# Will this change to a Trainium2 kernel pass its check?

The kernel runs 3 model parts in a row (tinyllama, hgrn, minicpm2) on the 8 cores of one Trainium2 chip. It is written with Tile and Bass and kept as a source tree under src/, which a build step joins into one file. The check builds it, runs it in the instruction-level simulator with the race detector on, and compares the outputs with a reference. The source before the change passes.

## The change

~~~diff
--- a/src/hgrn/mlp.py
+++ b/src/hgrn/mlp.py
@@ -4,19 +4,22 @@
 from src.hgrn.config import D, KT, OWNERS
 def row(cx, whole):
     return norm.gathered_row(cx, cx["sums_allxg2" + whole.name][:OWNERS], whole.groups, D, "row4", (7,), whole.name)
-def up(cx, part, whole, ring, early=False):
+def up(cx, part, whole, ring, early=0):
     x = cx["xg2_all" + whole.name]
     tokens = within(part, whole)
     hid = cx.tile("hid2", [128, 4, part.n], BF16, part.name)
     ktiles = [(k, x[:, k // 2, (k % 2) * whole.n + tokens.start : (k % 2) * whole.n + tokens.stop]) for k in range(KT)]
+    waiting = []
     for i in range(4):
         ps = cx.bank([128, 2, part.n], F32, ring)
         for side, at in enumerate((i * 128, 512 + i * 128)):
             last = matmul.accumulate(cx, [(ps[:, side], lambda k, at=at: cx.stream.ktile("wgu2", k, "wgu2_rest")[:, at : at + 128])], ktiles)
-        if early and i == 0:
-            yield last
-        glu.gated_pair(cx, ps[:], cx["row4" + whole.name][:, tokens], hid[:, i, :])
-        yield
+        waiting.append((i, ps))
+        if i >= early:
+            for j, ps in waiting:
+                glu.gated_pair(cx, ps[:], cx["row4" + whole.name][:, tokens], hid[:, j, :])
+            waiting = []
+        yield last
 def down(cx, part, ring):
     nc, hid, n = cx.nc, cx["hid2" + part.name], part.n
     out = cx.tile("part2", [128, 8, 2, n], BF16, part.name)
--- a/src/minicpm2/mlp.py
+++ b/src/minicpm2/mlp.py
@@ -8,8 +8,8 @@
     gate, lift = (cx.bank([SEQS, HIDDEN], F32, (n,)) for n in (4, 5))
     for k in range(KT):
         for ps, at in ((gate, 0), (lift, HIDDEN)):
-            nc.tensor.matmul(ps[:], lhsT=h[:, k // 2, k % 2, :], rhs=cx.stream.ktile("wgu3", k)[:, at : at + HIDDEN], start=k == 0, stop=k == KT - 1)
-        yield
+            last = nc.tensor.matmul(ps[:], lhsT=h[:, k // 2, k % 2, :], rhs=cx.stream.ktile("wgu3", k)[:, at : at + HIDDEN], start=k == 0, stop=k == KT - 1)
+        yield last
     side, hid = cx.tile("side3", [SEQS, HIDDEN], BF16), cx.tile("hid3", [SEQS, HIDDEN], BF16)
     nc.scalar.activation(out=side[:], in_=gate[:], func=ACT.Silu, scale=scale[:])
     nc.vector.scalar_tensor_tensor(out=hid[:], in0=lift[:], scalar=scale[:], in1=side[:], op0=ALU.mult, op1=ALU.mult)
--- a/src/schedule.py
+++ b/src/schedule.py
@@ -88,7 +88,7 @@
     cx.spare = (2, 3)
     some(turning, 6)
     go(projected)
-    summed, up, scale = finish1.reduce(cx, B, 6), mlp2.up(cx, A, A, (0, 1, 4, 5), early=True), mlp2.row(cx, A)
+    summed, up, scale = finish1.reduce(cx, B, 6), mlp2.up(cx, A, A, (0, 1, 4, 5), early=1), mlp2.row(cx, A)
     some(summed, 1)
     some(scale, 1)
     some(up, 1)
@@ -104,7 +104,6 @@
     some(up, 2)
     projected, down = project2.run(cx, TAIL, B, 6), mlp2.down(cx, A, ANY)
     some(projected, 2)
-    some(up, 1)
     go(projected, sent, up, finish1.store(cx, A, 5))
     tail = mlp2.few(cx, TAIL, TAIL, mlp2.row(cx, TAIL), (0, 1))
     cx.stream.hold(some(tail, 1))
@@ -114,23 +113,24 @@
     some(projected, 1)
     return projected, down
 def minicpm2(cx, projected, down):
-    body = (unit for stage in (mlp2.up(cx, BODY, BODY, (4, 5, 6), early=True), mlp2.down(cx, BODY, (4, 5, 6))) for unit in stage)
+    body = (unit for stage in (mlp2.up(cx, BODY, BODY, (4, 5, 6), early=2), mlp2.down(cx, BODY, (4, 5, 6))) for unit in stage)
     scale, asking, scored = mlp2.row(cx, BODY), qkv3.run(cx), scores.run(cx)
     go(projected)
     cx.stream.hold(some(asking, 1))
-    cx.stream.feed("wgu3", "wd3")
+    cx.stream.feed("wgu3")
     go(down, finish1.store(cx, B, 2), asking)
     some(scored, 1)
     some(scale, 1)
-    some(body, 1)
-    go(scale)
-    some(body, 1)
-    go(scored, mix.run(cx))
-    some(body, 5)
+    some(body, 2)
+    go(scale, scored, mix.run(cx))
+    some(body, 2)
     go(project3.run(cx))
     go(body, finish2.reduce(cx, A, A, 1), finish2.store(cx, A, 2))
     matmul.keep_warm(cx, 1024, 3)
-    go(mlp3.up(cx), mlp3.down(cx))
+    raised = mlp3.up(cx)
+    cx.stream.hold(some(raised, 1))
+    cx.stream.feed("wd3")
+    go(raised, mlp3.down(cx))
     last = finish3.run(cx)
     some(last, 1)
     go(finish2.reduce(cx, BODY, BODY, 3), finish2.store(cx, B, 2), last)
~~~

## Review

The change alters src/hgrn/mlp.py, src/minicpm2/mlp.py and src/schedule.py: gating is deferred behind later matmuls, and the feed of wd3 moves behind a hold. What order does src/schedule.py give to the units around these lines?

~~~text
$ cat -n src/schedule.py | sed -n '1,80p'
1	from concourse import bass, mybir
2	from src.common import arena, consts, matmul, vectors
3	from src.common.chunks import A, B, BODY, TAIL
4	from src.common.ctx import BF16, F32, Ctx
5	from src.common.exchange import Exchange
6	from src.common.stream import Stream
7	from src.common.weave import run as go, some
8	from src.tinyllama import plan as p1, inputs, qkv as qkv1, attention, project as project1, mlp as mlp1, finish as finish1
9	from src.hgrn import plan as p2, gates, scan, project as project2, mlp as mlp2, finish as finish2
10	from src.minicpm2 import plan as p3, cache, qkv as qkv3, scores, mix, project as project3, mlp as mlp3, finish as finish3
11	LOADS = p1.LOADS + p2.LOADS + p3.LOADS
12	BUFFERS = consts.BUFFERS + p1.BUFFERS + p2.BUFFERS + p3.BUFFERS + [b for load in LOADS for b in load.buffers()]
13	EXCHANGES = p1.EXCHANGES | p2.EXCHANGES | p3.EXCHANGES
14	GROUPS = (
15	    ("mixA", "mixB", "xg1A", "xg1B", "xg1 sums A", "xg1 sums B"),
16	    ("part1A", "y0gA", "y0g sums A"),
17	    ("zA", "part1B", "xg2A", "xg2 sums A", "y0gB", "y0g sums B"),
18	    ("zT", "xg2T", "xg2 sums T", "zD", "y0A", "part2T", "x3", "xg2D", "xg2 sums D", "part2A", "y0B"),
19	    ("m", "x4", "part2D", "y1A", "y2", "y1B"),
20	)
21	ORDERED = {getattr(mybir.EngineType, e) for e in ("PE", "Activation", "DVE", "Pool", "SP")}
22	ANY = tuple(range(7))
23	def run(tc, ins, outs):
24	    places = arena.solve(BUFFERS)
25	    with tc.tile_pool(name="arena", bufs=1) as sbuf, tc.psum_pool(name="banks", bufs=1) as psum:
26	        cx = Ctx(tc, dict(ins), outs, sbuf, psum, places)
27	        owned = bass.ds((cx.pid % 6) * 256, 256)
28	        for name in ("hgrn_w_o", "minicpm2_w_o"):
29	            cx.ins[name + "_own"] = cx.ins[name][:, owned]
30	        cx.stream = Stream(cx, LOADS)
31	        with tc.manual_schedule(engines=ORDERED):
32	            start(cx)
33	            minicpm2(cx, *hgrn(cx, tinyllama(cx)))
34	            cx.exchange.finish()
35	def start(cx):
36	    consts.warm(cx)
37	    consts.identity(cx, "ident", BF16)
38	    consts.identity(cx, "ident32", F32)
39	    inputs.load_angles(cx)
40	    inputs.load(cx)
41	    cx.stream.feed("wo1")
42	    cx.stream.feed("wgu1", count=10)
43	    inputs.load_own(cx)
44	    vectors.load(cx)
45	    cx.stream.feed("wgu1")
46	    cx.exchange = Exchange(cx, [[(name, EXCHANGES[name]) for name in group] for group in GROUPS])
47	def tinyllama(cx):
48	    qkv1.run(cx)
49	    consts.build(cx)
50	    attention.run(cx, {1: lambda: attention.send(cx, A), 2: lambda: attention.send(cx, B)})
51	    vectors.turn(cx)
52	    gates.prepare(cx)
53	    p1.join_ends(cx)
54	    first, second = project1.run(cx, A, 0), project1.run(cx, B, 1)
55	    some(first, 1)
56	    some(second, 1)
57	    go(first, second)
58	    up, scale = mlp1.up_by_rows(cx, A), mlp1.row(cx, A)
59	    cx.stream.hold(some(up, 1))
60	    cx.stream.feed("wd1", "wg2", "wp2", "wgu2", "k_past")
61	    some(up, 6)
62	    some(scale, 1)
63	    some(up, 3)
64	    go(scale)
65	    some(up, 4)
66	    scale, down = mlp1.row(cx, B), mlp1.down(cx, A, ANY)
67	    some(scale, 1)
68	    go(up)
69	    up = mlp1.up(cx, B, early=True)
70	    some(up, 1)
71	    go(scale)
72	    some(up, 2)
73	    go(down)
74	    return up
75	def hgrn(cx, up):
76	    summed = finish1.reduce(cx, A, 6)
77	    some(up, 2)
78	    some(summed, 1)
79	    some(up, 1)
80	    go(summed)
~~~

Those lines show the order up to the hgrn stage, where cx.stream.hold takes what some returns, and imports some and go from src.common.weave; they do not show their bodies. What order of units does the rest of src/schedule.py give in hgrn and minicpm2?

~~~text
$ cat -n src/schedule.py | sed -n '80,145p'
80	    go(summed)
81	    go(up)
82	    cx.stream.feed("wgu2_rest")
83	    p2.join_ends(cx)
84	    go(gates.run(cx, A, (0, 1, 2, 3, 4)), scan.run(cx, A, [A]))
85	    down, projected = mlp1.down(cx, B, ANY), project2.run(cx, A, A, 6)
86	    go(down)
87	    turning = cache.turn(cx, lambda: cx.spare)
88	    cx.spare = (2, 3)
89	    some(turning, 6)
90	    go(projected)
91	    summed, up, scale = finish1.reduce(cx, B, 6), mlp2.up(cx, A, A, (0, 1, 4, 5), early=True), mlp2.row(cx, A)
92	    some(summed, 1)
93	    some(scale, 1)
94	    some(up, 1)
95	    go(summed, scale)
96	    some(up, 1)
97	    gated = gates.run(cx, B, (0, 1, 2, 3, 4))
98	    cx.stream.hold(some(gated, 1))
99	    cx.stream.feed("wd2", "wq3")
100	    go(gated)
101	    sent = scan.run(cx, B, [TAIL, BODY])
102	    some(sent, 1)
103	    qkv3.prepare(cx)
104	    some(up, 2)
105	    projected, down = project2.run(cx, TAIL, B, 6), mlp2.down(cx, A, ANY)
106	    some(projected, 2)
107	    some(up, 1)
108	    go(projected, sent, up, finish1.store(cx, A, 5))
109	    tail = mlp2.few(cx, TAIL, TAIL, mlp2.row(cx, TAIL), (0, 1))
110	    cx.stream.hold(some(tail, 1))
111	    cx.stream.feed("v_past", "wp3")
112	    go(tail, turning, finish2.reduce(cx, TAIL, TAIL, 6))
113	    projected = project2.run(cx, BODY, B, 5)
114	    some(projected, 1)
115	    return projected, down
116	def minicpm2(cx, projected, down):
117	    body = (unit for stage in (mlp2.up(cx, BODY, BODY, (4, 5, 6), early=True), mlp2.down(cx, BODY, (4, 5, 6))) for unit in stage)
118	    scale, asking, scored = mlp2.row(cx, BODY), qkv3.run(cx), scores.run(cx)
119	    go(projected)
120	    cx.stream.hold(some(asking, 1))
121	    cx.stream.feed("wgu3", "wd3")
122	    go(down, finish1.store(cx, B, 2), asking)
123	    some(scored, 1)
124	    some(scale, 1)
125	    some(body, 1)
126	    go(scale)
127	    some(body, 1)
128	    go(scored, mix.run(cx))
129	    some(body, 5)
130	    go(project3.run(cx))
131	    go(body, finish2.reduce(cx, A, A, 1), finish2.store(cx, A, 2))
132	    matmul.keep_warm(cx, 1024, 3)
133	    go(mlp3.up(cx), mlp3.down(cx))
134	    last = finish3.run(cx)
135	    some(last, 1)
136	    go(finish2.reduce(cx, BODY, BODY, 3), finish2.store(cx, B, 2), last)
~~~

The first lines of src/schedule.py import Stream from src.common.stream and leave open what hold and feed do with the returned instruction. How do hold, feed and ktile in src/common/stream.py order the weight loads?

~~~text
$ cat -n src/common/stream.py | sed -n '1,80p'
1	from concourse import mybir
2	from src.common.ctx import BF16
3	RING = 4
4	class Load:
5	    def __init__(self, name, first, last, pieces):
6	        self.name, self.first, self.last, self.pieces = name, first, last, pieces
7	    def buffers(self):
8	        out = []
9	        for i, (shape, *_) in enumerate(self.pieces):
10	            size = 2
11	            for n in shape[1:]:
12	                size *= n
13	            out.append((f"{self.name}.{i}", size, self.first, self.last))
14	        return out
15	class Stream:
16	    def __init__(self, cx, loads):
17	        self.cx, self.turn, self.gate = cx, 0, None
18	        self.loads = {load.name: load for load in loads}
19	        self.arrived = {load.name: [] for load in loads}
20	        self.ring = [cx.tc.alloc_semaphore(f"weights{i}") for i in range(RING)]
21	    def feed(self, *names, count=None):
22	        for name in names:
23	            todo = self.loads[name].pieces[len(self.arrived[name]) :]
24	            for shape, fill, *prepare in todo[:count]:
25	                self._start(name, shape, fill, *prepare)
26	    def hold(self, instruction):
27	        self.gate = instruction
28	    def _start(self, name, shape, fill, prepare=None):
29	        cx, semaphore = self.cx, self.ring[self.turn % RING]
30	        self.turn += 1
31	        tile = cx.tile(f"{name}.{len(self.arrived[name])}", shape, BF16)
32	        parts = fill(cx.ins, tile)
33	        if prepare is not None:
34	            prepare(cx.nc, tile)
35	        with cx.tc.tile_critical(name="load", done={(semaphore, 16 * len(parts)): [tile]}):
36	            section = cx.tc.active_crit_inst
37	            for dst, src in parts:
38	                cx.nc.sync.dma_start(out=dst, in_=src).then_inc(semaphore, 16)
39	        if self.gate is not None:
40	            how = mybir.DependencyInfo(mybir.DependencyClass.Sync, mybir.DependencyReason.DATA)
41	            cx.tc.add_manual_dep(section, self.gate.ins.name, how, reason="weights held for an exchange")
42	            self.gate = None
43	        self.arrived[name].append(tile)
44	    def ktile(self, name, k, *more):
45	        for tile in [tile for load in (name, *more) for tile in self.arrived[load]]:
46	            if k < tile.shape[1]:
47	                return tile[:, k, :]
48	            k -= tile.shape[1]
49	        raise IndexError((name, k))
50	def by_ktiles(count, columns, chunk, parts):
51	    def piece(k, n):
52	        def fill(ins, t):
53	            out = []
54	            for at, src in parts(ins):
55	                src = src.rearrange("(kt p) n -> p kt n", p=128)[:, k : k + n]
56	                out.append((t[:, :, at : at + src.shape[2]], src))
57	            return out
58	        return [128, n, columns], fill
59	    return [piece(k, min(chunk, count - k)) for k in range(0, count, chunk)]
~~~

The first lines of src/schedule.py import run as go and some from src.common.weave without showing them. What do these two return and how do they interleave several generators?

~~~text
$ cat -n src/common/weave.py | sed -n '1,60p'
1	def run(*stages):
2	    for stage in stages:
3	        for _ in stage:
4	            pass
5	def some(stage, units):
6	    out = None
7	    for _ in range(units):
8	        out = next(stage, None)
9	    return out
~~~

src/common/weave.py shows that some returns the value of the last next call and go drains stages in turn; src/common/stream.py shows that hold gates the next piece on an instruction, and it places tiles through cx.tile, whose definition was not shown. With gating deferred, PSUM banks stay live longer. How does src/common/ctx.py place tiles and banks?

~~~text
$ cat -n src/common/ctx.py | sed -n '1,80p'
1	from concourse import mybir
2	BF16, F32, I32 = mybir.dt.bfloat16, mybir.dt.float32, mybir.dt.int32
3	ALU, ACT = mybir.AluOpType, mybir.ActivationFunctionType
4	BANK = 2048
5	class Ctx:
6	    def __init__(self, tc, ins, outs, sbuf, psum, places):
7	        self.tc, self.nc, self.ins, self.outs = tc, tc.nc, ins, outs
8	        self.sbuf, self.psum, self.places = sbuf, psum, places
9	        self.live, self.turns = {}, {}
10	        self.pid = self.nc.sync.partition_id()
11	    def tile(self, name, shape, dtype, chunk=""):
12	        place = name + chunk if name + chunk in self.places else name
13	        offset, step, slots = self.places[place]
14	        turn = self.turns.get(place, 0)
15	        self.turns[place] = turn + 1
16	        size = 2 if dtype == BF16 else 4
17	        for n in shape[1:]:
18	            size *= n
19	        assert size <= step, f"{name}: {size} bytes in a buffer of {step}"
20	        t = self.sbuf.tile(list(shape), dtype, offset=offset + (turn % slots) * step, name=f"{name}{turn}")
21	        self.live[name + chunk] = t
22	        return t
23	    def __getitem__(self, name):
24	        return self.live[name]
25	    def bank(self, shape, dtype, ring):
26	        turn = self.turns.get(ring, 0)
27	        self.turns[ring] = turn + 1
28	        return self.psum.tile(list(shape), dtype, offset=ring[turn % len(ring)] * BANK, name=f"bank{ring[turn % len(ring)]}")
~~~

src/schedule.py shows mlp3.up and mlp3.down drained together after matmul.keep_warm. What does src/minicpm2/mlp.py read from wgu3 and wd3, and which banks does it use?

~~~text
$ cat -n src/minicpm2/mlp.py | sed -n '1,50p'
1	from src.common import transpose
2	from src.common.ctx import ACT, ALU, BF16, F32
3	from src.minicpm2.config import DEPTH, HIDDEN, KT, SEQS
4	from src.minicpm2.qkv import gained
5	def up(cx):
6	    nc = cx.nc
7	    h, scale = gained(cx, cx["x4_all"], "minicpm2_g_m", "h4")
8	    gate, lift = (cx.bank([SEQS, HIDDEN], F32, (n,)) for n in (4, 5))
9	    for k in range(KT):
10	        for ps, at in ((gate, 0), (lift, HIDDEN)):
11	            nc.tensor.matmul(ps[:], lhsT=h[:, k // 2, k % 2, :], rhs=cx.stream.ktile("wgu3", k)[:, at : at + HIDDEN], start=k == 0, stop=k == KT - 1)
12	        yield
13	    side, hid = cx.tile("side3", [SEQS, HIDDEN], BF16), cx.tile("hid3", [SEQS, HIDDEN], BF16)
14	    nc.scalar.activation(out=side[:], in_=gate[:], func=ACT.Silu, scale=scale[:])
15	    nc.vector.scalar_tensor_tensor(out=hid[:], in0=lift[:], scalar=scale[:], in1=side[:], op0=ALU.mult, op1=ALU.mult)
16	    ps = cx.bank([120, 4, SEQS], BF16, (6,))
17	    for k in range(4):
18	        transpose.to_bank(cx, ps[:, k, :], [(0, hid[:, k * 120 : k * 120 + 120])])
19	    nc.vector.tensor_copy(cx.tile("hidT3", [120, 4, SEQS], BF16)[:], ps[:])
20	    yield
21	def down(cx):
22	    nc, hid = cx.nc, cx["hidT3"]
23	    ps = cx.bank([128, 384], F32, (0,))
24	    nc.vector.memset(ps[:], 0.0)
25	    for i in range(4):
26	        for k in range(4):
27	            nc.tensor.matmul(ps[32 * i : 32 * i + SEQS, :], lhsT=hid[:, k, :], rhs=cx.stream.ktile("wd3", k)[:, i * 384 : i * 384 + 384], start=k == 0, stop=k == 3)
28	    nc.scalar.mul(cx.tile("part3", [128, 384], BF16)[:], ps[:], DEPTH)
29	    yield
~~~

src/common/ctx.py picks a bank by turn modulo the ring and passes an explicit offset; src/schedule.py line 117 draws BODY banks from (4, 5, 6). Does src/minicpm2/mix.py use these banks before the deferred gating?

~~~text
$ cat -n src/minicpm2/mix.py | sed -n '1,60p'
1	from src.common import transpose
2	from src.common.ctx import ALU, BF16, F32
3	from src.minicpm2.config import BLOCKS, ROWS, SEQS
4	from src.minicpm2.plan import past
5	def run(cx):
6	    nc, p, new_v = cx.nc, cx["p3"], cx["new_v"]
7	    ps = cx.bank([128, BLOCKS, ROWS], BF16, (4,))
8	    for k in range(BLOCKS):
9	        transpose.to_bank(cx, ps[:, k, :], [(0, p[:, k * 128 : k * 128 + 128])])
10	    spread = cx.tile("spread3", [ROWS, SEQS], BF16)
11	    nc.vector.tensor_tensor(out=spread[:], in0=cx["own3"][:], in1=p[:, 640:641].to_broadcast([ROWS, SEQS]), op=ALU.mult)
12	    new = cx.bank([SEQS, ROWS], BF16, (5,))
13	    transpose.to_bank(cx, new, [(0, spread[:])])
14	    pT, p_new = cx.tile("pT3", [128, BLOCKS, ROWS], BF16), cx["p_new"]
15	    nc.vector.tensor_copy(pT[:], ps[:])
16	    nc.scalar.copy(p_new[:SEQS], new[:])
17	    yield
18	    out = cx.bank([128, 6, 64], F32, (6,))
19	    nc.vector.memset(out[:], 0.0)
20	    for q in range(6):
21	        for k in range(BLOCKS + 1):
22	            for i in range(4):
23	                b = 4 * q + i
24	                weights, values = (pT[:, k], past(cx, "v_past", b, k)) if k < BLOCKS else (p_new, new_v[:])
25	                nc.tensor.matmul(out[32 * i : 32 * i + 3, q, :], lhsT=weights[:, 3 * b : 3 * b + 3], rhs=values, start=k == 0, stop=k == BLOCKS)
26	    yield
27	    _send(cx, out)
28	def _send(cx, out):
29	    nc = cx.nc
30	    m4 = cx.tile("m4", [128, 6, 64], BF16)
31	    nc.vector.tensor_copy(m4[:], out[:])
32	    ps = cx.bank([64, 6, 128], BF16, (0,))
33	    for q in range(6):
34	        transpose.to_bank(cx, ps[:, q, :], [(0, m4[:, q, :])])
35	    mA, mB = cx.tile("mA", [128, SEQS], BF16), cx.tile("mB", [64, SEQS], BF16)
36	    for g, to in enumerate((mA[0:64], mA[64:128], mB[:])):
37	        src = ps[:].rearrange("p q (i r) -> p q i r", r=32)[:, :, :, g]
38	        nc.vector.tensor_copy(to.rearrange("p (q i) -> p q i", i=4), src)
39	    cx.exchange.send_192("m", cx["m_full"], cx["m_half"], mA[:], mB[:])
~~~

src/minicpm2/mix.py lines 7, 12 and 18 take banks 4, 5 and 6 while mlp2.up would still hold its first banks. src/common/ctx.py line 28 gives psum.tile an explicit offset, so two live tiles could be asked for the same bank, and src/schedule.py line 31 opens a manual_schedule. Which lines of docs/ describe these in full?

~~~text
$ grep -rnE 'offset=N|manual_schedule|pool\.tile\(.*offset|same bytes|overlapping tile' docs
(library or docs, not printed)
~~~

The docs hits pointed to programming-models/02-tile.md lines 48 to 62. What does that page say of a tile read after another tile took its bytes?

~~~text
$ cat -n docs/trainium-docs/programming-models/02-tile.md | sed -n '44,72p'
(library or docs, not printed)
~~~

The docs hits also pointed to programming-models/02-tile.md lines 184 to 194, where listed engines keep written order and Tile adds the waits that data needs. What does that section say of a written order that the waits contradict?

~~~text
$ cat -n docs/trainium-docs/programming-models/02-tile.md | sed -n '182,212p'
(library or docs, not printed)
~~~

src/schedule.py line 97 passes banks 0 to 4 to gates.run, next to the A part's ring (0, 1, 4, 5). Are banks of that ring still ungated when gates.run asks for them?

~~~text
$ cat -n src/hgrn/gates.py | sed -n '1,50p'
1	from src.common import glu, matmul, norm, vectors
2	from src.common.ctx import ACT, ALU, BF16, F32
3	from src.hgrn.config import D, KT, OWNERS
4	COLUMNS = {"f0": 0, "u0": 256, "f1u1": 128, "y0": 448, "y1": 512}
5	def prepare(cx):
6	    half = cx.tile("half_bias", [128, 2], F32)
7	    cx.nc.vector.tensor_scalar(out=half[:], in0=vectors.columns(cx, "hgrn_b_f", 2), scalar1=1.5, scalar2=0.5, op0=ALU.add, op1=ALU.mult)
8	def run(cx, chunk, banks):
9	    x, n = cx["y0g_all" + chunk.name], chunk.n
10	    ktiles = [(k, x[:, k // 2, (k % 2) * n : (k % 2) * n + n]) for k in range(KT)]
11	    ps, keeps = {}, []
12	    scale = norm.gathered_row(cx, cx["sums_ally0g" + chunk.name][:OWNERS], chunk.groups, D, "row3", (7,), chunk.name)
13	    for (name, at), bank in zip(COLUMNS.items(), banks):
14	        ps[name] = cx.bank([128, n], F32, (bank,))
15	        last = matmul.accumulate(cx, [(ps[name][:], lambda k: cx.stream.ktile("wg2", k)[:, at : at + 128])], ktiles)
16	        if name == "f0":
17	            next(scale)
18	        if name == "f1u1":
19	            next(scale)
20	            row = cx["row3" + chunk.name]
21	            keeps.append(_keep_and_feed(cx, 0, ps["f0"][:], ps["u0"][:], row))
22	            keeps.append(_keep_and_feed(cx, 1, ps[name][0:64], ps[name][64:128], row))
23	        yield last
24	    sides = [cx.tile("side2", [rows, n], BF16) for rows in (128, 64)]
25	    glu.silu_scaled(cx, ps["y0"][:], row[:], sides[0][:])
26	    glu.silu_scaled(cx, ps["y1"][64:128], row[64:128], sides[1][:])
27	    cx.live["channels" + chunk.name] = [(*keep, side) for keep, side in zip(keeps, sides)]
28	def _keep_and_feed(cx, n, f, u, row):
29	    nc, (rows, tokens) = cx.nc, f.shape
30	    shape = [rows, tokens]
31	    pre, tanh = cx.tile("gate_pre", shape, F32), cx.tile("gate_tanh", shape, F32)
32	    nc.vector.tensor_tensor(out=pre[:], in0=f, in1=row[:rows], op=ALU.mult)
33	    nc.scalar.activation(out=tanh[:], in_=pre[:], func=ACT.Tanh, scale=0.5, bias=cx["half_bias"][:rows, n : n + 1])
34	    lift, feed = cx.tile("lift2", shape, F32), cx.tile("feed", shape, F32)
35	    at = u.start_partition()
36	    nc.vector.tensor_tensor(out=lift[:], in0=u, in1=row[at : at + rows], op=ALU.mult)
37	    keep, leave = cx.tile("keep", shape, F32), cx.tile("leave", shape, F32)
38	    nc.vector.tensor_scalar(out=leave[:], in0=tanh[:], scalar1=-0.5, scalar2=0.5, op0=ALU.mult, op1=ALU.add)
39	    nc.vector.tensor_scalar(out=keep[:], in0=tanh[:], scalar1=0.5, scalar2=0.5, op0=ALU.mult, op1=ALU.add)
40	    nc.vector.scalar_tensor_tensor(out=feed[:], in0=lift[:], scalar=vectors.column(cx, "hgrn_b_u", n)[:rows], in1=leave[:], op0=ALU.add, op1=ALU.mult)
41	    return keep, feed
~~~

docs 02-tile.md line 48 says that the first write of a tile placed by offset waits for the last use of tiles written before it on its bytes; line 206 says that in a manual_schedule region the compile stops if the pool slot an instruction needs is freed only by a later one on its own engine. gates.py follows the gating of the first two A pairs. src/minicpm2/mix.py showed banks 4 and 5 written and read in its first unit. Which engine does gated_pair use on the bank?

~~~text
$ grep -rnE . src/common/glu.py
1:from src.common.ctx import ACT, ALU, BF16, F32
2:def silu_scaled(cx, ps, scale, out):
3:    nc, (rows, n) = cx.nc, ps.shape
4:    pre = cx.tile("pre", [128, n], F32)
5:    nc.vector.tensor_tensor(out=pre[:rows], in0=ps, in1=scale, op=ALU.mult)
6:    nc.scalar.activation(out=out, in_=pre[:rows], func=ACT.Silu)
7:def gated_pair(cx, ps, scale, out):
8:    nc, n = cx.nc, ps.shape[2]
9:    pre, side = cx.tile("pre", [128, 2, n], F32), cx.tile("side", [128, n], BF16)
10:    nc.vector.tensor_tensor(out=pre[:], in0=ps, in1=scale.unsqueeze(1).to_broadcast([128, 2, n]), op=ALU.mult)
11:    nc.scalar.activation(out=side[:], in_=pre[:, 0], func=ACT.Silu)
12:    nc.vector.tensor_tensor(out=out, in0=side[:], in1=pre[:, 1], op=ALU.mult)
13:def gated_split(cx, ps, scale, out):
14:    nc, n = cx.nc, ps.shape[1]
15:    pre, lift, side = cx.tile("pre", [64, n], F32), cx.tile("lift", [64, n], BF16), cx.tile("side", [64, n], BF16)
16:    nc.vector.tensor_tensor(out=pre[:], in0=ps[0:64], in1=scale[0:64], op=ALU.mult)
17:    nc.scalar.activation(out=side[:], in_=pre[:], func=ACT.Silu)
18:    nc.vector.tensor_tensor(out=lift[:], in0=ps[64:128], in1=scale[64:128], op=ALU.mult)
19:    nc.vector.tensor_tensor(out=out, in0=side[:], in1=lift[:], op=ALU.mult)
~~~

glu.py line 10 reads the bank on nc.vector. Does the check stop on a cycle of waits at bank 4?

## Verdict

1. Change: mlp2.up holds the first `early` banks ungated until unit `early`; minicpm2 runs two BODY units after the first units of scored and scale and before go(scale, scored, mix.run); wd3 is fed behind mlp3.up's first unit.
2. Part A: the second unit gates both pairs before gates.run (schedule.py 94-100) takes banks 0 to 4. Summed and row were passed 6 and (7,), so no shared bank was found there.
3. wd3: the gate is a tensor matmul reading wgu3 (minicpm2/mlp.py 11); down reads wd3 later (line 27). Feed order is kept. The arena and semaphore internals were not opened, so they stay open with low weight.
4. BODY, before: gated_pair followed the row, and the second unit gated bank 4 before mix.run.
5. BODY, now: ring (4, 5, 6) gives banks 4 and 5 to the two units (ctx.py 25-28). Gating comes only in the third unit, written after go(scale, scored, mix.run).
6. mix.py 7-9 transposes into bank 4, and 12-13 into bank 5. By 02-tile.md line 48 that first write waits for the old tile's last use, the multiply on nc.vector (glu.py 10).
7. That multiply is written after nc.vector.tensor_copy(pT) (mix.py 15), which reads those transposes. DVE is in ORDERED (schedule.py 21, 31), so the written order holds: transpose waits for multiply, multiply for copy, copy for transpose.
8. Line 206 of that page describes the stop for a slot freed only later on the same engine; this cycle passes through two engines, so that it stops too is an inference. This risk weighs most: deadlock.

Forecast: deadlock.

## The check

~~~text
tile_stack_tinyllama_hgrn_minicpm2.py: 41 modules, 1426 lines
E   concourse.bass_interp.DeadlockException: Deadlock detected!
E   Tile bank4_3893 (needed by I-3894, InstMatmult from src/common/transpose.py:6) is waiting for a slot of tag 'offset=8192 bytes=2048 bufs=1 align_bytes=32' of pool 'banks' (bufs=1); all of that tag's slots are held by bank4_3838.
E   If the tiles on a line above must be live at the same time, raise bufs= for their tag or give some of them another tag.
E   If tiles on the same bytes must be live at the same time, give one of them other bytes, for example with offset= or a larger ring window.
Core 0 deadlocked waiting for tile slot bank4_3893 (space=PSUM, bytes=262144, tag=Some("offset=8192 bytes=2048 bufs=1 align_bytes=32_banks_98")) in I-3894
(cores stuck: [0]; every core's waits and its program are in check.log)
1 failed
~~~

## Finding the cause

The output answers that the check stopped on tile slots: bank4_3893, needed by I-3894 at transpose.py:6, waits for bank4_3838. A cure could give mix.py two other banks or move the gating. Which blocked instructions and tiles does check.log list beside this pair?

~~~text
$ grep -rnE 'bank[0-9]_|I-38(3|4|5|6|7|8|9)|waiting' check.log
2:Core 0, ins I-3895, InstMatmult from src/common/transpose.py:6 deadlocked waiting for instruction I-3894, InstMatmult from src/common/transpose.py:6 to start in instruction I-3895
3:Core 0, ins I-3896, InstMatmult from src/common/transpose.py:6 deadlocked waiting for instruction I-3894, InstMatmult from src/common/transpose.py:6 to start in instruction I-3896
4:Core 0, ins I-3896, InstMatmult from src/common/transpose.py:6 deadlocked waiting for instruction I-3895, InstMatmult from src/common/transpose.py:6 to start in instruction I-3896
5:Core 0, ins I-3897, InstMatmult from src/common/transpose.py:6 deadlocked waiting for instruction I-3894, InstMatmult from src/common/transpose.py:6 to start in instruction I-3897
6:Core 0, ins I-3897, InstMatmult from src/common/transpose.py:6 deadlocked waiting for instruction I-3896, InstMatmult from src/common/transpose.py:6 to start in instruction I-3897
7:Core 0, ins I-3897, InstMatmult from src/common/transpose.py:6 deadlocked waiting for instruction I-3895, InstMatmult from src/common/transpose.py:6 to start in instruction I-3897
8:Core 0, ins I-3898, InstMatmult from src/common/transpose.py:6 deadlocked waiting for instruction I-3897, InstMatmult from src/common/transpose.py:6 to start in instruction I-3898
9:Core 0, ins I-3898, InstMatmult from src/common/transpose.py:6 deadlocked waiting for instruction I-3894, InstMatmult from src/common/transpose.py:6 to start in instruction I-3898
10:Core 0, ins I-3898, InstMatmult from src/common/transpose.py:6 deadlocked waiting for instruction I-3896, InstMatmult from src/common/transpose.py:6 to start in instruction I-3898
11:Core 0, ins I-3898, InstMatmult from src/common/transpose.py:6 deadlocked waiting for instruction I-3895, InstMatmult from src/common/transpose.py:6 to start in instruction I-3898
12:Core 0, ins I-3902, InstMatmult from src/common/transpose.py:6 deadlocked waiting for instruction I-3898, InstMatmult from src/common/transpose.py:6 to start in instruction I-3902
13:Core 0, ins I-3904, InstTensorCopy from src/minicpm2/mix.py:15 deadlocked waiting for instruction I-3897, InstMatmult from src/common/transpose.py:6 to complete in instruction I-3904
14:Core 0, ins I-3904, InstTensorCopy from src/minicpm2/mix.py:15 deadlocked waiting for instruction I-3894, InstMatmult from src/common/transpose.py:6 to complete in instruction I-3904
15:Core 0, ins I-3904, InstTensorCopy from src/minicpm2/mix.py:15 deadlocked waiting for instruction I-3896, InstMatmult from src/common/transpose.py:6 to complete in instruction I-3904
16:Core 0, ins I-3904, InstTensorCopy from src/minicpm2/mix.py:15 deadlocked waiting for instruction I-3898, InstMatmult from src/common/transpose.py:6 to complete in instruction I-3904
17:Core 0, ins I-3904, InstTensorCopy from src/minicpm2/mix.py:15 deadlocked waiting for instruction I-3895, InstMatmult from src/common/transpose.py:6 to complete in instruction I-3904
[cut]
~~~

The output names transposes into offset 8192, which is bank 4, and says nothing of SBUF buffers. With the BODY gating now behind mix, the phases of hid2 and row4 matter too. Which phases does src/hgrn/plan.py give to hid2, row4 and part2?

~~~text
$ cat -n src/hgrn/plan.py | sed -n '1,70p'
1	from src.common.chunks import A, B, BODY, TAIL
2	from src.common.ctx import BF16, F32
3	from src.common.stream import Load, by_ktiles
4	from src.hgrn.config import KT
5	BUFFERS = [
6	    ("half_bias", 8, "in", "gatesB"), ("bias_o", 512, "in", "proj2B"), ("ones_row", 384, "in", "proj2B"),
7	    ("row3", 768, "gatesA", "gatesB", 2), ("gate_pre", 768, "gatesA", "gatesB", 2), ("gate_tanh", 768, "gatesA", "gatesB", 2),
8	    ("keep", 768, "gatesA", "gatesB", 4), ("leave", 768, "gatesA", "gatesB", 2), ("feed", 768, "gatesA", "gatesB", 4),
9	    ("lift2", 768, "gatesA", "gatesB", 2), ("side2", 384, "gatesA", "gatesB", 4), ("trail", 768, "gatesA", "gatesB", 4),
10	    ("z", 384, "gatesA", "mix", 4), ("z_full", 3072, "upB", "tail"), ("z_half", 3456, "upB", "tail"), ("z_fullT", 384, "gatesB", "tail"), ("z_halfT", 448, "gatesB", "tail"),
11	    ("xn2", 1536, "downB", "proj3", 3), ("xg2", 768, "downB", "mix", 3), ("xg2_allA", 6144, "upB", "proj3"), ("xg2_allT", 768, "gatesB", "proj3"), ("xg2_allD", 5376, "gatesB", "proj3"),
12	    ("row4", 768, "mid", "proj3", 3), ("hid2", 1536, "mid", "proj3", 3),
13	    ("part2A", 6144, "up2", "up3"), ("part2T", 768, "up2", "up3"), ("part2D", 5376, "up2", "up3"), ("recv2A", 6144, "gatesB", "proj3"), ("recv2T", 768, "gatesB", "proj3"), ("recv2D", 5376, "tail", "up3"),
14	    ("y1", 1536, "up2", "fin3"), ("x3", 100, "up2", "up3"), ("x3_all", 832, "gatesB", "qkv3"),
15	]
16	def rows_192(name):
17	    def fill(ins, t):
18	        src = ins[name]
19	        whole = src.rearrange("(c r) n -> r c n", r=192)
20	        pairs = src.rearrange("(j h r) n -> h r j n", h=2, r=192)
21	        return [(t[:, 0:8], whole[0:128]), (t[0:64, 8:12], pairs[0, 128:192]), (t[64:128, 8:12], pairs[1, 128:192])]
22	    return [([128, KT, 256], fill)]
23	_gate_up = by_ktiles(KT, 1024, 1, lambda ins: [(0, ins["hgrn_w_mgate"]), (512, ins["hgrn_w_mup"])])
24	LOADS = [
25	    Load("wg2", "upA", "gatesB", by_ktiles(KT, 640, 2, lambda ins: [(0, ins["hgrn_w_f"]), (256, ins["hgrn_w_u"]), (448, ins["hgrn_w_y"])])),
26	    Load("wp2", "upA", "proj2B", rows_192("hgrn_w_o_own")),
27	    Load("wgu2", "upA", "proj3", _gate_up[:3]),
28	    Load("wgu2_rest", "gatesA", "proj3", _gate_up[3:]),
29	    Load("wd2", "gatesB", "proj3", by_ktiles(4, 1536, 1, lambda ins: [(0, ins["hgrn_w_mdown"])])),
30	]
31	def join_ends(cx):
32	    for t in cx.stream.arrived["wg2"]:
33	        cx.nc.scalar.copy(t[:, :, 192:256], t[:, :, 384:448])
34	def _part(c):
35	    return {
36	        "z": [("z_full", c.name, [128, 8, c.n], BF16), ("z_half", c.name, [128, 9, c.n], BF16)],
37	        "xg2": [("xg2_all", c.name, [128, 8, 2 * c.n], BF16)],
38	        "xg2 sums ": [("sums_all", "xg2" + c.name, [8, c.n], F32)],
39	        "part2": [("recv2", c.name, [128, 8, 2 * c.n], BF16)],
40	    }
41	EXCHANGES = {name + c.name: tiles for c in (A, TAIL, BODY) for name, tiles in _part(c).items()}
42	EXCHANGES |= {"y1" + c.name: [("dram", "y1" + c.name, [8, c.n // c.groups, c.groups * 256], BF16)] for c in (A, B)}
43	EXCHANGES["x3"] = [("x3_all", "", [128, 8, 50], BF16)]
~~~

The output leaves open how SBUF bytes are shared. How does src/common/arena.py use the phases named in the plans?

~~~text
$ cat -n src/common/arena.py | sed -n '1,60p'
1	import random
2	from src.common.timeline import STAGE
3	LIMIT = 207 * 1024
4	ALIGN = 32
5	TRIES = 4000
6	def solve(buffers):
7	    rows = []
8	    for name, size, first, last, *slots in buffers:
9	        step, slots = -(-size // ALIGN) * ALIGN, slots[0] if slots else 1
10	        rows.append((step * slots, name, STAGE[first], STAGE[last], step, slots))
11	    assert len({r[1] for r in rows}) == len(rows), "two buffers share a name"
12	    tops = []
13	    for seed in range(TRIES):
14	        shuffle = random.Random(seed)
15	        weight = {r[1]: r[0] * (r[3] - r[2] + 2) * shuffle.uniform(0.4, 1.0) for r in rows}
16	        places, top = _place(sorted(rows, key=lambda r: (-weight[r[1]], r[1])))
17	        if top <= LIMIT:
18	            return places
19	        tops.append(top)
20	    raise AssertionError(f"no room: {min(tops)}; needed by stage {_needed(rows)}")
21	def _place(rows):
22	    placed, places = [], {}
23	    for total, name, first, last, step, slots in rows:
24	        at = 0
25	        for low, high in sorted((o, o + t) for o, t, f, l in placed if f <= last and first <= l):
26	            if at + total <= low:
27	                break
28	            at = max(at, high)
29	        placed.append((at, total, first, last))
30	        places[name] = (at, step, slots)
31	    return places, max(o + t for o, t, _, _ in placed)
32	def _needed(rows):
33	    return {stage: sum(r[0] for r in rows if r[2] <= n <= r[3]) for stage, n in STAGE.items()}
~~~

src/schedule.py line 87 hands cache.turn a ring that line 88 sets to (2, 3). Do the cache transposes leave banks 2 and 3 before mix.run, so that mix could use them?

~~~text
$ cat -n src/minicpm2/cache.py | sed -n '1,30p'
1	from src.common import transpose
2	from src.common.ctx import BF16
3	from src.minicpm2.config import BLOCKS, PAIRS
4	from src.minicpm2.plan import past
5	def turn(cx, ring):
6	    nc = cx.nc
7	    kT = cx.tile("kT3", [128, PAIRS, 642], BF16)
8	    for j in range(PAIRS):
9	        ps = cx.bank([128, BLOCKS * 128], BF16, ring())
10	        for two in range(2):
11	            blocks = [(k * 128, past(cx, "k_past", 2 * j + two, k)) for k in range(BLOCKS)]
12	            transpose.to_bank(cx, ps, blocks, at=two * 64)
13	        (nc.scalar.copy if j % 2 else nc.vector.tensor_copy)(kT[:, j, 0:640], ps[:])
14	        yield
~~~

Which instructions of src/common/softmax.py read the scores tile, and does any run after p3 is complete?

~~~text
$ grep -rnE . src/common/softmax.py
1:from concourse import mybir
2:from src.common.ctx import ACT, ALU, F32
3:def exponents(cx, scores, weights):
4:    nc, n = cx.nc, scores.shape[0]
5:    low = cx.tile("tiny", [n, 1], F32)
6:    nc.vector.reduce_max(out=low[:], in_=scores, axis=mybir.AxisListType.X, negate=True)
7:    total = cx.tile("tiny", [n, 1], F32)
8:    nc.scalar.activation(out=weights, in_=scores, func=ACT.Exp, bias=low[:], accum_out=total[:])
9:    return total
10:def normalise(cx, weights, total, engine=None):
11:    nc = cx.nc
12:    inverse = cx.tile("tiny", [total.shape[0], 1], F32)
13:    nc.vector.reciprocal(inverse[:], total[:])
14:    (engine or nc.vector).tensor_scalar(out=weights, in0=weights, scalar1=inverse[:], scalar2=None, op0=ALU.mult)
~~~

check.log answers that mix.py's transposes and its copy at line 15 are blocked behind I-3894. plan.py keeps row4 and hid2 from mid to proj3; arena.py separates overlapping spans, without showing stage numbers. cache.py drains before, and softmax.py reads the scores tile in max and Exp, before p3 is final. Do banks 2 and 3 for mix's first tiles cure the wait?

The message names bank4_3893, offset 8192, needed by transpose I-3894 and held by bank4_3838. In src/schedule.py early=2 makes mlp2.up put two BODY matmul groups into banks 4 and 5 and defer their gated_pair to its third unit. The call go(scale, scored, mix.run(cx)) is written ahead of that unit. src/minicpm2/mix.py line 7 asks for bank 4 and line 12 for bank 5, so the transposes wait for the gating multiply on nc.vector (src/common/glu.py line 10). The multiply for bank 4 is written behind mix.py's copy of the bank 4 transposes (line 15) on the same ordered engine, which closes the cycle there. Banks 2 and 3 lie outside that ring, and softmax reads the scores before p3 is complete.

~~~diff
--- a/src/minicpm2/mix.py
+++ b/src/minicpm2/mix.py
@@ -4,12 +4,12 @@
 from src.minicpm2.plan import past
 def run(cx):
     nc, p, new_v = cx.nc, cx["p3"], cx["new_v"]
-    ps = cx.bank([128, BLOCKS, ROWS], BF16, (4,))
+    ps = cx.bank([128, BLOCKS, ROWS], BF16, (2,))
     for k in range(BLOCKS):
         transpose.to_bank(cx, ps[:, k, :], [(0, p[:, k * 128 : k * 128 + 128])])
     spread = cx.tile("spread3", [ROWS, SEQS], BF16)
     nc.vector.tensor_tensor(out=spread[:], in0=cx["own3"][:], in1=p[:, 640:641].to_broadcast([ROWS, SEQS]), op=ALU.mult)
-    new = cx.bank([SEQS, ROWS], BF16, (5,))
+    new = cx.bank([SEQS, ROWS], BF16, (3,))
     transpose.to_bank(cx, new, [(0, spread[:])])
     pT, p_new = cx.tile("pT3", [128, BLOCKS, ROWS], BF16), cx["p_new"]
     nc.vector.tensor_copy(pT[:], ps[:])
~~~

The check likely passes: the two ungated BODY groups keep banks 4 and 5 through mix, whose first tiles use 2 and 3 after softmax has read the scores. Bank 6 is free again before the third BODY group. What remains uncertain is the later feed of wd3.

~~~text
tile_stack_tinyllama_hgrn_minicpm2.py: 41 modules, 1426 lines
Relative error of output 0 in the simulator: 4.647e-03
Relative error of output 1 in the simulator: 6.338e-03
Relative error of output 2 in the simulator: 6.594e-03
1 passed
~~~

The fix was run again with one part left out at a time (lines of the changed kernel):
- src/minicpm2/mix.py:7: needed; without it: E   concourse.bass_interp.DeadlockException: Deadlock detected!
- src/minicpm2/mix.py:12: needed; without it: E   concourse.bass_interp.DeadlockException: Deadlock detected!

## Why

With early=2, mlp2.up leaves two BODY matmul groups ungated in banks 4 and 5, and src/schedule.py writes mix.run before the unit that gates them. In src/minicpm2/mix.py, line 7 takes bank 4: its transposes wait for the gating multiply on nc.vector (src/common/glu.py line 10), written behind their copy on the same ordered engine (mix.py line 15). The build stopped with bank4_3893 waiting for the slot held by bank4_3838. With mix's first two tiles on banks 2 and 3 the check passed. Leaving out either edit brought a deadlock again; those results print no tiles, so the waits for bank 5 are not shown.

The build stopped where mix took a bank still holding a BODY group whose gating was written later; the check passed, before the change and after the fix, where no bank mix took held an ungated BODY group.

Read before the verdict: src/schedule.py:1-80, src/schedule.py:80-145, src/common/stream.py:1-80, src/common/weave.py:1-60, src/common/ctx.py:1-80, src/minicpm2/mlp.py:1-50, src/minicpm2/mix.py:1-60, docs/trainium-docs/programming-models/02-tile.md:44-72, docs/trainium-docs/programming-models/02-tile.md:182-212, src/hgrn/gates.py:1-50.
